# Will this change to a Trainium2 kernel pass its check?

The kernel runs 3 model parts in a row (lintf, moonenc, read2) on the 8 cores of one Trainium2 chip. It is written with Tile and Bass and kept as a source tree under src/, which a build step joins into one file. The check builds it, runs it in the instruction-level simulator with the race detector on, and compares the outputs with a reference. The source before the change passes.

## The change

~~~diff
--- a/src/lintf/finish.py
+++ b/src/lintf/finish.py
@@ -1,4 +1,3 @@
-from src.common import warm
 from src.common.arena import PSUM
 from src.common.core import Alu, counts, touch, whole
 from src.common.products import product, row_of_ones
@@ -19,12 +18,11 @@
     done = {}
     with k.tc.tile_critical(name="lintf_finish", done=done):
         touch(k.nc.vector, t.y0[0])
-        warm.inline(k, 2, 8)
         total(k, t, 0, 0, BANK).then_inc(k.mm, 1)
         k.nc.tensor.nop().then_inc(k.pace, 1)
         k.nc.vector.wait_ge(k.mm, 1)
         add(k, t, 0, 0, BANK).then_inc(k.mm_d, 1)
         counts(done, (k.mm, 1))
-        done[(k.mm_d, 1)] = [t.y0[0], t.part[0], t.res, k.const.ones, k.const.b_mdown, k.const.ident, k.banks[BANK], k.banks[2]]
+        done[(k.mm_d, 1)] = [t.y0[0], t.part[0], t.res, k.const.ones, k.const.b_mdown, k.const.ident, k.banks[BANK]]
         whole(done)
 
--- a/src/lintf/layer.py
+++ b/src/lintf/layer.py
@@ -3,7 +3,7 @@
 from src.lintf import attend, fold, mlp, outproj
 from src.lintf import finish as last
 from src.lintf import rest as other
-from src.lintf.config import FIRST, WIDTH
+from src.lintf.config import FIRST, OWN, WIDTH
 def attend_and_share(k, t):
     attend.run(k, t)
     with exchange.open_(k, 1, t.mixA) as cc:
@@ -40,9 +40,8 @@
         send_tiles(k, cc, t.part[1], t.yq)
 def total(k, t):
     other.total(k, t)
-def keep_rows(k, t):
-    rows = k.nc.dram_tensor("y0_mine", [96, 1024], BF)
-    for y0, cols in zip(t.y0, (slice(0, FIRST), slice(FIRST, WIDTH))):
-        k.nc.sync.dma_start(out=rows[:, cols], in_=y0[:])
+def keep_rows(k, t, c, rows=None):
+    rows = rows or k.nc.dram_tensor("y0_mine", [OWN, WIDTH], BF)
+    k.nc.sync.dma_start(out=rows[:, (slice(0, FIRST), slice(FIRST, WIDTH))[c]], in_=t.y0[c][:])
     return rows
 
--- a/src/read2/plan.py
+++ b/src/read2/plan.py
@@ -36,8 +36,8 @@
         ("tiny", "moon", 36192, (128, 4), F32),
         ("ms", "moon", 36224, (128, 1), F32),
         ("rstd", "moon", 36256, (128, 1), F32),
-        *((f"oA{g}", "moon", 41600 + 2304 * g, (128, 2, 576), BF) for g in range(4)),
-        ("stA", "moon", 50816, (128, 8, 2), F32),
+        *((f"oA{g}", "live", (2560, 4864, 17952, 20256)[g], (128, 2, 576), BF) for g in range(4)),
+        ("stA", "live", 7168, (128, 8, 2), F32),
         ("res", "mail", 0, (128, 576), BF),
     ])
     t.oA = [getattr(t, f"oA{g}") for g in range(4)]
--- a/src/read2/table.py
+++ b/src/read2/table.py
@@ -3,24 +3,24 @@
 def flip(k, t, q, b, base):
     if b >= 4:
         k.nc.tensor.wait_ge((k.flip_a, k.flip_d)[b % 2], b // 2 - 1)
-    bank = k.half(base + b % 4)
+    bank = k.banks[base + b % 4]
     for kk in range(4):
-        put = k.nc.tensor.transpose(bank[:, 128 * kk:128 * kk + 128], t.tab[q][:, b, 128 * kk:128 * kk + 128], k.const.ident[:])
+        put = k.nc.tensor.matmul(bank[:, 128 * kk:128 * kk + 128], t.tab[q][:, b, 128 * kk:128 * kk + 128], k.const.ident[:], start=True, stop=True)
     put.then_inc(k.flip, 1)
 def keep(k, t, q, b, base):
     engine, event = ((k.nc.scalar, k.flip_a), (k.nc.vector, k.flip_d))[b % 2]
     engine.wait_ge(k.flip, b + 1)
-    src = k.half(base + b % 4)[:, :512].rearrange("p (k v) -> p k v", k=4)
+    src = k.banks[base + b % 4].rearrange("p (k v) -> p k v", k=4)
     (engine.tensor_copy if b % 2 else engine.copy)(t.wide[q][:, :, 128 * b:128 * b + 128], src).then_inc(event, 1)
 def last(k, t, q, base):
-    nc, bank = k.nc, k.half(base)
+    nc, bank = k.nc, k.banks[base]
     nc.tensor.wait_ge(k.flip_a, 3)
     for b in range(4):
         for g in range(2):
-            put = nc.tensor.transpose(bank[64 * g:64 * g + 64, 128 * b:128 * b + 128], t.tab[q][:, 4 * g + b, 512:], k.const.ident[:])
+            put = nc.tensor.matmul(bank[64 * g:64 * g + 64, 128 * b:128 * b + 128], t.tab[q][:, 4 * g + b, 512:], k.const.ident[:], start=True, stop=True)
     put.then_inc(k.flip, 1)
     nc.scalar.wait_ge(k.flip, 9)
-    nc.scalar.copy(t.last[q][:], bank[:, :512]).then_inc(k.flip_a, 1)
+    nc.scalar.copy(t.last[q][:], bank[:]).then_inc(k.flip_a, 1)
 def run(k, t, q):
     done, b, base = {}, k.banks, PSUM["table"][0]
     with k.tc.tile_critical(name=f"table{q}", done=done):
--- a/src/schedule.py
+++ b/src/schedule.py
@@ -41,24 +41,25 @@
     table.run(k, rt, 3)
     n = weights.run("load_moon1", n, up1, pace=4)
     moonenc.attend_and_share(k, mt, 0, 4)
+    y0 = lintf.keep_rows(k, lt, 0)
     table.run(k, rt, 4)
     moonenc.finish(k, mt, 0, 0, lintf.rest(k, lt, 3, 4, 2))
-    n = weights.run("load_table0", n, moonenc_plan.qkvo_loads(mt, ins, 1) + tables[:1] + tables[5:], pace=5)
+    n = weights.run("load_table0", n, moonenc_plan.qkvo_loads(mt, ins, 1) + tables[:1] + tables[5:] + read2_plan.mlp_loads(rt, ins), pace=5)
     moonenc.enter_and_share(k, mt, 1, mt.x, lintf.rest(k, lt, 7, 5, 1))
     table.run(k, rt, 0)
     moonenc.attend_and_share(k, mt, 1, 4, lambda: lintf.share_rest(k, lt))
+    read2.clear(k, rt)
     table.run(k, rt, 5)
-    n = weights.run("load_read", n, dn1 + read2_plan.mlp_loads(rt, ins) + tables[1:2], pace=7)
+    n = weights.run("load_table1", n, dn1 + tables[1:2], pace=7)
     moonenc.finish(k, mt, 1, 0, read2.fold(k, rt))
     read2.enter_and_share(k, rt, mt.x)
-    lintf.total(k, lt)
-    y0 = lintf.keep_rows(k, lt)
-    read2.clear(k, rt)
     moonenc.round_rows(k, mt)
     read2.gate_and_share(k, rt)
     table.run(k, rt, 1)
     read2.sum_and_share(k, rt)
+    lintf.total(k, lt)
+    y0 = lintf.keep_rows(k, lt, 1, y0)
     halves = [(y0[:, 512 * c:512 * c + 512], outs[0][:, 512 * c:512 * c + 512]) for c in range(2)]
-    read2.read_and_share(k, rt, halves, (mt.y1[:], outs[1]), 7)
+    read2.read_and_share(k, rt, halves, (mt.y1[:], outs[1]), 3)
     read2.finish(k, rt, outs[2], 30)
 
~~~

## Review

The diff moves the oA and stA tiles, splits keep_rows, shifts lintf.total later and changes table transposes to matmuls. What does src/schedule.py set as the full order around these calls?

~~~text
$ cat -n src/schedule.py | sed -n '1,75p'
1	from src.common import constants, core, norms, own, stream
2	from src.lintf import fold
3	from src.lintf import layer as lintf
4	from src.lintf import plan as lintf_plan
5	from src.moonenc import layer as moonenc
6	from src.moonenc import plan as moonenc_plan
7	from src.read2 import layer as read2
8	from src.read2 import plan as read2_plan
9	from src.read2 import table
10	def run(tc, ins, outs):
11	    k = core.Core(tc)
12	    k.const, k.norm, k.own = constants.place(k), norms.place(k), own.place(k)
13	    lt, mt, rt = lintf_plan.place(k), moonenc_plan.place(k), read2_plan.place(k)
14	    with tc.manual_schedule():
15	        program(k, lt, mt, rt, ins, outs)
16	    k.close()
17	def program(k, lt, mt, rt, ins, outs):
18	    weights = stream.Stream(k)
19	    tables = read2_plan.table_loads(rt, ins)
20	    n = weights.run("load_first", 0, lintf_plan.first_loads(lt, ins), queues=lintf_plan.FIRST_QUEUES)
21	    norms.prepare(k)
22	    constants.prepare(k)
23	    fold.selectors(k, lt)
24	    own.prepare(k)
25	    (early, down), small = lintf_plan.later_loads(lt, ins), constants.late_loads(k.const, ins) + moonenc_plan.angle_loads(mt, ins)
26	    n = weights.run("load_lintf", n, early + small + moonenc_plan.qkvo_loads(mt, ins, 0))
27	    lintf.attend_and_share(k, lt)
28	    constants.turn_late(k)
29	    lintf.project_and_share(k, lt)
30	    lintf.fold_up(k, lt)
31	    moonenc.heads(k, mt)
32	    moonenc.tables(k, mt)
33	    (up0, dn0), (up1, dn1) = (moonenc_plan.mlp_loads(mt, ins, l) for l in range(2))
34	    n = weights.run("load_down", n, down + tables[2:3], pace=1)
35	    n = weights.run("load_moon0", n, up0 + tables[3:4], pace=2)
36	    lintf.expand_and_share(k, lt, 8)
37	    table.run(k, rt, 2)
38	    lintf.finish(k, lt)
39	    n = weights.run("load_table3", n, dn0 + tables[4:5], pace=3)
40	    moonenc.enter_and_share(k, mt, 0, lt.y0[0], lintf.rest(k, lt, 0, 3, 4, mt.x))
41	    table.run(k, rt, 3)
42	    n = weights.run("load_moon1", n, up1, pace=4)
43	    moonenc.attend_and_share(k, mt, 0, 4)
44	    table.run(k, rt, 4)
45	    moonenc.finish(k, mt, 0, 0, lintf.rest(k, lt, 3, 4, 2))
46	    n = weights.run("load_table0", n, moonenc_plan.qkvo_loads(mt, ins, 1) + tables[:1] + tables[5:], pace=5)
47	    moonenc.enter_and_share(k, mt, 1, mt.x, lintf.rest(k, lt, 7, 5, 1))
48	    table.run(k, rt, 0)
49	    moonenc.attend_and_share(k, mt, 1, 4, lambda: lintf.share_rest(k, lt))
50	    table.run(k, rt, 5)
51	    n = weights.run("load_read", n, dn1 + read2_plan.mlp_loads(rt, ins) + tables[1:2], pace=7)
52	    moonenc.finish(k, mt, 1, 0, read2.fold(k, rt))
53	    read2.enter_and_share(k, rt, mt.x)
54	    lintf.total(k, lt)
55	    y0 = lintf.keep_rows(k, lt)
56	    read2.clear(k, rt)
57	    moonenc.round_rows(k, mt)
58	    read2.gate_and_share(k, rt)
59	    table.run(k, rt, 1)
60	    read2.sum_and_share(k, rt)
61	    halves = [(y0[:, 512 * c:512 * c + 512], outs[0][:, 512 * c:512 * c + 512]) for c in range(2)]
62	    read2.read_and_share(k, rt, halves, (mt.y1[:], outs[1]), 7)
63	    read2.finish(k, rt, outs[2], 30)
~~~

The change also reworks table.flip and table.last. What does src/read2/table.py order around their banks?

~~~text
$ cat -n src/read2/table.py | sed -n '1,60p'
1	from src.common.arena import PSUM
2	from src.common.core import counts, whole
3	def flip(k, t, q, b, base):
4	    if b >= 4:
5	        k.nc.tensor.wait_ge((k.flip_a, k.flip_d)[b % 2], b // 2 - 1)
6	    bank = k.half(base + b % 4)
7	    for kk in range(4):
8	        put = k.nc.tensor.transpose(bank[:, 128 * kk:128 * kk + 128], t.tab[q][:, b, 128 * kk:128 * kk + 128], k.const.ident[:])
9	    put.then_inc(k.flip, 1)
10	def keep(k, t, q, b, base):
11	    engine, event = ((k.nc.scalar, k.flip_a), (k.nc.vector, k.flip_d))[b % 2]
12	    engine.wait_ge(k.flip, b + 1)
13	    src = k.half(base + b % 4)[:, :512].rearrange("p (k v) -> p k v", k=4)
14	    (engine.tensor_copy if b % 2 else engine.copy)(t.wide[q][:, :, 128 * b:128 * b + 128], src).then_inc(event, 1)
15	def last(k, t, q, base):
16	    nc, bank = k.nc, k.half(base)
17	    nc.tensor.wait_ge(k.flip_a, 3)
18	    for b in range(4):
19	        for g in range(2):
20	            put = nc.tensor.transpose(bank[64 * g:64 * g + 64, 128 * b:128 * b + 128], t.tab[q][:, 4 * g + b, 512:], k.const.ident[:])
21	    put.then_inc(k.flip, 1)
22	    nc.scalar.wait_ge(k.flip, 9)
23	    nc.scalar.copy(t.last[q][:], bank[:, :512]).then_inc(k.flip_a, 1)
24	def run(k, t, q):
25	    done, b, base = {}, k.banks, PSUM["table"][0]
26	    with k.tc.tile_critical(name=f"table{q}", done=done):
27	        for n in range(8):
28	            flip(k, t, q, n, base)
29	            keep(k, t, q, n, base)
30	        last(k, t, q, base)
31	        counts(done, (k.flip, 9))
32	        done[(k.flip_a, 5)] = [t.tab[q], k.const.ident, t.wide[q], t.last[q], *b[base:base + 4]]
33	        done[(k.flip_d, 4)] = [t.wide[q], b[base + 1], b[base + 3]]
34	        whole(done)
~~~

The change puts oA0 to oA3 and stA into the live region. Which tiles in src/ are placed in live, and where is the region itself defined?

~~~text
$ grep -rnE '"live"' src
src/common/arena.py:10:    "live": (186944, 25888),
src/moonenc/plan.py:14:        ("pT", "live", 0, (128, 4608), BF),
src/moonenc/plan.py:15:        ("turn", "live", 0, (96, 4, 8, 16, 2), F32),
src/moonenc/plan.py:16:        ("out", "live", 4096, (52, 8, 3, 96), BF),
src/moonenc/plan.py:17:        ("vB", "live", 4608, (52, 768), BF),
src/moonenc/plan.py:18:        ("gT", "live", 0, (128, 13, 96), BF),
src/moonenc/plan.py:19:        ("got", "live", 17952, (128, 8, 3, 96), BF),
src/moonenc/plan.py:23:        ("mix", "live", 9216, (128, 6, 52), BF),
src/moonenc/plan.py:24:        ("mixT", "live", 9856, (52, 8, 96), BF),
src/moonenc/plan.py:25:        ("hd_k", "live", 9216, (96, 8, 52), BF),
src/moonenc/plan.py:26:        ("hd_q", "live", 10048, (96, 8, 52), BF),
src/moonenc/plan.py:27:        ("mixA", "live", 11392, (52, 8, 96), BF),
src/moonenc/plan.py:28:        ("h", "live", 12928, (96, 416), BF),
src/moonenc/plan.py:29:        ("hT", "live", 24896, (128, 4, 96), BF),
src/moonenc/plan.py:30:        ("x", "live", 22848, (96, 416), F32),
src/moonenc/plan.py:31:        ("nm", "live", 24512, (128, 6), BF),
src/moonenc/plan.py:32:        ("inv", "live", 24544, (128, 6), F32),
src/moonenc/plan.py:33:        ("tab", "live", 24576, (96, 2, 16, 2), F32),
src/moonenc/plan.py:34:        ("raw", "live", 22848, (128, 6, 2, 16), BF),
src/moonenc/plan.py:35:        ("y1", "live", 12928, (96, 416), BF),
src/lintf/plan.py:26:        ("sT", "live", 0, (128, 6, 2, 256), BF),
src/lintf/plan.py:27:        ("qkT", "live", 6144, (128, 3, 768), BF),
src/lintf/plan.py:28:        *((f"yp{i}", "live", 2048 * i, (128, 416), BF) for i in range(6)),
src/lintf/plan.py:31:        ("mix", "live", 13856, (128, 6, 128), BF),
src/lintf/plan.py:34:        ("res", "live", 13856, (96, 1024), F32),
src/lintf/plan.py:36:        ("h2", "live", 19616, (96, 1024), BF),
~~~

The change loads read2's mlp weights earlier, at load_table0. Which tiles in src/ are placed in the moon region?

~~~text
$ grep -rnE '"moon"' src
src/common/arena.py:7:    "moon": (9792, 66560),
src/moonenc/plan.py:4:    rows = [(f"w_{n}{l}", "moon", 3328 * j, (KP, 4, 416), BF) for j, n in enumerate("qkv") for l in range(2)]
src/moonenc/plan.py:5:    rows += [(f"w_o{l}", "moon", 9984, (52, 8, 416), BF) for l in range(2)]
src/moonenc/plan.py:9:            (f"w_up{l}", "moon", at, (KP + 1, 4, 1664), BF),
src/moonenc/plan.py:10:            (f"w_dn{l}", "moon", at + 13312, (128, 13, 416), BF),
src/moonenc/plan.py:11:            (f"b_dn{l}", "moon", at + 24128, (1, 416), BF),
src/moonenc/plan.py:13:    return k.arena.place_all("moon", rows + [
src/read2/plan.py:8:        ("P", "moon", 0, (128, 3, 512), BF),
src/read2/plan.py:9:        ("PT", "moon", 3072, (128, 3, 4, 128), BF),
src/read2/plan.py:10:        ("acc", "moon", 6144, (128, 576), F32),
src/read2/plan.py:13:        ("diag", "moon", 9600, (128, 8, 128), BF),
src/read2/plan.py:14:        ("w_gu", "moon", 16640, (128, 5, 2, 192), BF),
src/read2/plan.py:15:        ("w_dn", "moon", 20480, (96, 2, 640), BF),
src/read2/plan.py:16:        ("x2", "moon", 23040, (16, 640), BF),
src/read2/plan.py:17:        ("sg", "moon", 24320, (128, 192), F32),
src/read2/plan.py:18:        ("hid", "moon", 25088, (128, 192), BF),
src/read2/plan.py:19:        ("hidT", "moon", 25472, (96, 2, 128), BF),
src/read2/plan.py:22:        ("xK", "moon", 27424, (128, 5, 128), BF),
src/read2/plan.py:23:        ("sq", "moon", 28704, (128, 5, 128), BF),
src/read2/plan.py:25:        ("yA", "moon", 31264, (128, 8, 5, 16), BF),
src/read2/plan.py:26:        ("z", "moon", 32544, (128, 5, 16), F32),
src/read2/plan.py:29:        ("hf", "moon", 34304, (128, 6, 128), BF),
src/read2/plan.py:30:        ("mx", "moon", 35840, (128, GROUPS), F32),
src/read2/plan.py:31:        ("sums", "moon", 35904, (128, GROUPS), F32),
src/read2/plan.py:32:        ("neg", "moon", 35968, (128, 4), F32),
src/read2/plan.py:33:        ("alpha", "moon", 36000, (128, 4), F32),
src/read2/plan.py:34:        ("wt", "moon", 36128, (128, 8), F32),
src/read2/plan.py:35:        ("all", "moon", 36160, (128, 8), F32),
src/read2/plan.py:36:        ("tiny", "moon", 36192, (128, 4), F32),
src/read2/plan.py:37:        ("ms", "moon", 36224, (128, 1), F32),
src/read2/plan.py:38:        ("rstd", "moon", 36256, (128, 1), F32),
src/read2/plan.py:39:        *((f"oA{g}", "moon", 41600 + 2304 * g, (128, 2, 576), BF) for g in range(4)),
src/read2/plan.py:40:        ("stA", "moon", 50816, (128, 8, 2), F32),
src/lintf/plan.py:22:        ("w_dn", "moon", 54912, (128, 4, 1024), BF),
src/lintf/plan.py:25:        ("part0", "flip", 0, (96, 8, 416), BF), ("part1", "moon", 0, (96, 8, 608), BF),
src/lintf/plan.py:37:        ("y0_0", "mail", 0, (96, 416), BF), ("y0_1", "moon", 9984, (96, 608), BF),
~~~

The grep placed w_up of moonenc in moon at an offset named at, and w_dn and b_dn at at + 13312 and at + 24128. What offsets do the two layers take, and which tiles share live with the moved oA and stA?

~~~text
$ cat -n src/moonenc/plan.py | sed -n '1,56p'
1	from src.common.core import BF, F32
2	from src.moonenc.config import KP
3	def place(k):
4	    rows = [(f"w_{n}{l}", "moon", 3328 * j, (KP, 4, 416), BF) for j, n in enumerate("qkv") for l in range(2)]
5	    rows += [(f"w_o{l}", "moon", 9984, (52, 8, 416), BF) for l in range(2)]
6	    for l in range(2):
7	        at = 16640 + 24960 * l
8	        rows += [
9	            (f"w_up{l}", "moon", at, (KP + 1, 4, 1664), BF),
10	            (f"w_dn{l}", "moon", at + 13312, (128, 13, 416), BF),
11	            (f"b_dn{l}", "moon", at + 24128, (1, 416), BF),
12	        ]
13	    return k.arena.place_all("moon", rows + [
14	        ("pT", "live", 0, (128, 4608), BF),
15	        ("turn", "live", 0, (96, 4, 8, 16, 2), F32),
16	        ("out", "live", 4096, (52, 8, 3, 96), BF),
17	        ("vB", "live", 4608, (52, 768), BF),
18	        ("gT", "live", 0, (128, 13, 96), BF),
19	        ("got", "live", 17952, (128, 8, 3, 96), BF),
20	        ("kB", "flip", 51200, (128, 768), BF),
21	        ("qB", "flip", 52736, (128, 768), BF),
22	        ("V", "flip", 54304, (128, 6, 53), BF),
23	        ("mix", "live", 9216, (128, 6, 52), BF),
24	        ("mixT", "live", 9856, (52, 8, 96), BF),
25	        ("hd_k", "live", 9216, (96, 8, 52), BF),
26	        ("hd_q", "live", 10048, (96, 8, 52), BF),
27	        ("mixA", "live", 11392, (52, 8, 96), BF),
28	        ("h", "live", 12928, (96, 416), BF),
29	        ("hT", "live", 24896, (128, 4, 96), BF),
30	        ("x", "live", 22848, (96, 416), F32),
31	        ("nm", "live", 24512, (128, 6), BF),
32	        ("inv", "live", 24544, (128, 6), F32),
33	        ("tab", "live", 24576, (96, 2, 16, 2), F32),
34	        ("raw", "live", 22848, (128, 6, 2, 16), BF),
35	        ("y1", "live", 12928, (96, 416), BF),
36	    ])
37	def weight(t, name, l):
38	    return getattr(t, f"{name}{l}")
39	def qkvo_loads(t, ins, l):
40	    out = []
41	    for n in "kqv":
42	        w = weight(t, f"w_{n}", l)
43	        out.append((w, w[:], ins[f"moonenc_w_{n}"][l].rearrange("(p k) n -> p k n", p=KP)))
44	    w = weight(t, "w_o", l)
45	    return out + [(w, w[:], ins["moonenc_w_o"][l].rearrange("(h e) n -> e h n", h=8))]
46	def mlp_loads(t, ins, l):
47	    up, dn, bd = (weight(t, n, l) for n in ("w_up", "w_dn", "b_dn"))
48	    return [
49	        (up, up[:KP], ins["moonenc_w_up"][l].rearrange("(p k) n -> p k n", p=KP)),
50	        (up, up[KP:, 3, :], ins["moonenc_b_up"][l].rearrange("(o n) -> o n", o=1)),
51	    ], [
52	        (dn, dn[:], ins["moonenc_w_down"][l].rearrange("(k p) n -> p k n", p=128)),
53	        (bd, bd[:], ins["moonenc_b_down"][l].rearrange("(o n) -> o n", o=1)),
54	    ]
55	def angle_loads(t, ins):
56	    return [(t.raw, t.raw[:, :, j, :], ins[n].rearrange("(i p) n -> p i n", p=128)) for j, n in enumerate(("moonenc_cos", "moonenc_sin"))]
~~~

src/read2/table.py imports counts and whole from src/common/core.py. What are k.banks, k.half, touch, counts and whole?

~~~text
$ cat -n src/common/core.py | sed -n '1,38p'
1	from concourse import mybir
2	from src.common import arena
3	BF, F32 = mybir.dt.bfloat16, mybir.dt.float32
4	Act, Alu, AX = mybir.ActivationFunctionType, mybir.AluOpType, mybir.AxisListType
5	EVENTS = (
6	    "stat", "rsq", "shift", "scaled",
7	    "flip", "flip_a", "flip_d",
8	    "mm", "mm_a", "mm_d",
9	    "low", "exp", "top",
10	    "val", "val_a",
11	    "score", "score_a", "score_d",
12	    "pv", "pv_d", "pv_a",
13	    "e0", "e1", "e2", "e3",
14	)
15	class Core:
16	    def __init__(self, tc):
17	        self.tc, self.nc = tc, tc.nc
18	        nc = self.nc
19	        self.arena = arena.Arena(nc)
20	        self.pairs = [nc.alloc_psum_tensor(f"pair{b}", [128, 1024], F32) for b in range(arena.PAIRED // 2)]
21	        single = [nc.alloc_psum_tensor(f"bank{b}", [128, 512], F32) for b in range(arena.PAIRED, arena.BANKS)]
22	        self.banks = [pair[:, 512 * h:512 * h + 512] for pair in self.pairs for h in range(2)] + [one[:] for one in single]
23	        for name in EVENTS:
24	            setattr(self, name, tc.alloc_semaphore(name))
25	        self.pace = tc.alloc_semaphore("pace")
26	    def half(self, b):
27	        return self.banks[b].bitcast(BF)
28	    def close(self):
29	        self.arena.close()
30	def counts(done, *pairs):
31	    for event, count in pairs:
32	        done.setdefault((event, count), [])
33	def whole(done):
34	    for event, tensors in done.items():
35	        handles = {str(one.name): one for one in (getattr(t, "tensor", t) for t in tensors)}
36	        done[event] = [one[:] for one in handles.values()]
37	def touch(engine, *tensors):
38	    engine.clobber_nop([engine.lower_ap(getattr(t, "tensor", t)[:]) for t in tensors])
~~~

The diff shifts lintf.total later, and src/lintf/layer.py hands total to src/lintf/rest.py. Which banks, tiles and semaphores does total use there?

~~~text
$ cat -n src/lintf/rest.py | sed -n '1,42p'
1	from src.common import warm
2	from src.common.arena import PSUM
3	from src.common.core import counts, touch, whole
4	from src.common.products import product
5	from src.lintf import finish
6	from src.lintf.config import FIRST, HALF
7	BANKS = PSUM["lintf.rest"]
8	class Groups:
9	    def __init__(self, k, t, first, count, idle, x=None):
10	        self.k, self.t, self.first, self.x, self.count, self.idle = k, t, first, x, count, idle
11	    def fill(self):
12	        k, t = self.k, self.t
13	        for m in range(self.count):
14	            i, h = divmod(self.first + m, 2)
15	            bank, cols = k.banks[BANKS[m % 2]][:, :HALF], slice(FIRST + HALF * h, FIRST + HALF * h + HALF)
16	            if m >= 2:
17	                k.nc.tensor.wait_ge(k.e3, m - 1)
18	            product(k, bank, [(t.hidT[:, kk, i, :], t.w_dn[:, kk, cols]) for kk in range(4)]).then_inc(k.e2, 1)
19	            k.nc.scalar.wait_ge(k.e2, m + 1)
20	            k.nc.scalar.copy(t.yq[i][:, HALF * h:HALF * h + HALF], bank).then_inc(k.e3, 1)
21	        warm.inline(k, PSUM["idle"], self.idle)
22	    def after(self):
23	        if self.x is not None:
24	            self.k.nc.scalar.copy(self.x[:], self.t.y0[0][:]).then_inc(self.k.e1, 1)
25	    def end(self, done):
26	        k, t = self.k, self.t
27	        counts(done, (k.e2, self.count))
28	        tiles = {(self.first + m) // 2 for m in range(self.count)}
29	        done[(k.e3, self.count)] = [t.hidT, t.w_dn, *(t.yq[i] for i in sorted(tiles)), *(k.banks[b] for b in BANKS)]
30	        if self.x is not None:
31	            done[(k.e1, 1)] = [self.x, t.y0[0]]
32	def total(k, t):
33	    done = {}
34	    with k.tc.tile_critical(name="lintf_rest", done=done):
35	        touch(k.nc.vector, t.y0[1])
36	        for h in range(2):
37	            finish.total(k, t, 1, h, BANKS[h]).then_inc(k.mm, 1)
38	            k.nc.vector.wait_ge(k.mm, h + 1)
39	            finish.add(k, t, 1, h, BANKS[h]).then_inc(k.mm_d, 1)
40	        counts(done, (k.mm, 2))
41	        done[(k.mm_d, 2)] = [t.y0[1], t.part[1], t.res, k.const.ones, k.const.b_mdown, k.const.ident, *(k.banks[b] for b in BANKS)]
42	        whole(done)
~~~

Total now stays pending through enter, gate and sum: which lines of src/read2 use the tiles lying over part1 and y0_1 or the moved ones?

~~~text
$ grep -rnE 't\.(P|PT|acc|diag|hf|oA|stA|w_gu|w_dn|x2|o|st)\b' src/read2
src/read2/layer.py:25:    with exchange.open_(k, 5 + len(t.oA), t.stA, *t.oA, slot, room) as cc:
src/read2/layer.py:28:        exchange.to_first(k, cc, ((4,), (t.stA,), t.st), (range(5, 5 + len(t.oA)), t.oA, t.o))
src/read2/readout.py:14:        nc.vector.tensor_scalar(t.hf[:, kk, :], t.xK[:, kk, :], gain[:, kk:kk + 1], None, op0=Alu.mult).then_inc(k.e3, 1)
src/read2/readout.py:17:        put = nc.vector.tensor_scalar(t.hf[rows, 4 + g, :], t.xK[rows, 4, :], gain[rows, 4:5], None, op0=Alu.mult)
src/read2/readout.py:27:        k.nc.tensor.matmul(out, t.hf[:, kk, :], t.wide[q][:, kk, GROUP * g:GROUP * g + GROUP], start=kk == 0, stop=False)
src/read2/readout.py:30:    k.nc.tensor.matmul(out, t.hf[:, 4 + g, :], t.last[q][:], start=False, stop=True).then_inc(k.score, 1)
src/read2/readout.py:50:    softmax.weights(k, t.P[:, n % 3, :], k.banks[LOGITS[n % 4]], t.rstd[:], t.neg[:, c:c + 1], t.sums[:, n:n + 1]).then_inc(k.exp, 1)
src/read2/readout.py:56:        put = k.nc.tensor.transpose(k.half(FLIP[n % 2])[:, 128 * v:128 * v + 128], t.P[:, n % 3, 128 * v:128 * v + 128], k.const.ident[:])
src/read2/readout.py:62:    k.nc.vector.tensor_copy(t.PT[:, n % 3].rearrange("p v t -> p (v t)"), k.half(FLIP[n % 2])[:, :512]).then_inc(k.flip_d, 1)
src/read2/readout.py:71:            put = k.nc.tensor.matmul(k.banks[bank][:, :cols.stop - cols.start], t.PT[:, n % 3, v, :], t.tab[q][:, 4 * g + v, cols],
src/read2/readout.py:81:        put = nc.vector.scalar_tensor_tensor(t.st[:, 1:2], t.st[:, 1:2], t.alpha[:, c:c + 1], t.tiny[:, c:c + 1], op0=Alu.mult, op1=Alu.add)
src/read2/readout.py:83:        put = nc.vector.tensor_reduce(t.st[:, 1:2], new, axis=AX.X, op=Alu.add)
src/read2/readout.py:85:        put = nc.vector.tensor_scalar(t.st[:, 0:1], t.neg[:, c:c + 1], -1.0, None, op0=Alu.mult)
src/read2/readout.py:91:        src, dst = k.banks[bank][:, :cols.stop - cols.start], (t.o if last else t.acc)[:, cols]
src/read2/readout.py:93:            put = nc.vector.scalar_tensor_tensor(dst, t.acc[:, cols], t.alpha[:, c:c + 1], src, op0=Alu.mult, op1=Alu.add)
src/read2/readout.py:101:        touch(k.nc.vector, t.xK, t.hf, t.mx, t.neg, t.PT, t.acc, t.o)
src/read2/readout.py:102:        touch(k.nc.scalar, t.sq, t.P, t.sums, t.alpha)
src/read2/readout.py:152:    done[(k.val, 4)] = [t.st]
src/read2/readout.py:154:        t.o, t.hA, t.xK, t.hf, *t.wide, *t.last, *t.tab, t.mx, t.neg, t.P, t.PT, t.sums, t.alpha, t.acc, t.tiny, k.const.cols, k.const.ident, *b, *more,
src/read2/merge.py:9:        for one in t.oA:
src/read2/merge.py:11:        k.nc.gpsimd.memset(t.hf[:, KT - 1:, :], 0.0)
src/read2/merge.py:12:        k.nc.gpsimd.memset(t.stA[:], 1.0).then_inc(k.e0, 1)
src/read2/merge.py:13:        done[(k.e0, 1)] = [*t.oA, t.stA, t.hf]
src/read2/merge.py:17:    softmax.lowest(k, t.tiny[:, 0:1], t.stA[:, :, 0]).then_inc(k.e0, 1)
src/read2/merge.py:19:    softmax.weights(k, t.wt[:], t.stA[:, :, 0], 1.0, t.tiny[:, 0:1]).then_inc(k.e1, 1)
src/read2/merge.py:21:    nc.vector.tensor_tensor(t.all[:], t.wt[:], t.stA[:, :, 1], op=Alu.mult)
src/read2/merge.py:31:        flips.gain_out(nc.vector, t.diag[:, r, :], k.const.ident[:], t.all[:, r:r + 1]).then_inc(k.e2, 1)
src/read2/merge.py:32:        flips.gain_out(nc.scalar, t.diag[:, r + 1, :], k.const.ident[:], t.all[:, r + 1:r + 2]).then_inc(k.mm_a, 1)
src/read2/merge.py:36:        touch(nc.vector, t.tiny, t.wt, t.all, t.diag, t.res)
src/read2/merge.py:37:        touch(nc.scalar, t.wt, t.diag, t.res)
src/read2/merge.py:43:                put = nc.tensor.matmul(b[bank][:, :last - first], t.diag[:, r, :], t.oA[r // 2][:, r % 2, first:last], start=r == 0, stop=r == 7)
src/read2/merge.py:50:        done[(k.mm_a, 5)] = [t.res, *t.oA, t.stA, t.tiny, t.wt, t.all, t.diag, k.const.ident, b[2], b[BANKS[0]], b[BANKS[1]]]
src/read2/gate.py:15:            n, w = rows_of(kk), t.w_gu[:, kk].rearrange("p j n -> p (j n)")
src/read2/gate.py:19:        done[(self.k.e3, 1)] = [self.t.w_gu, self.k.const.cols]
src/read2/gate.py:29:        put = nc.tensor.matmul(ps[:, :2 * HID], t.xK[:n, kk, :], t.w_gu[:n, kk].rearrange("p j n -> p (j n)"), start=kk == 0, stop=kk == KT - 1)
src/read2/gate.py:47:        put = product(k, out, [(t.w_dn[:, m, 128 * kk:128 * kk + 128], t.hidT[:, m, :]) for m in range(2)])
src/read2/gate.py:68:        done[(k.pv_d, 1)] = [t.yT, t.xA, t.xK, t.w_gu, t.sg, t.hid, t.hidT, k.const.ident, b[0], b[2], b[3], *more]
src/read2/gate.py:69:        done[(k.pv, 2)] += [t.w_dn]
src/read2/plan.py:43:    t.oA = [getattr(t, f"oA{g}") for g in range(4)]
src/read2/plan.py:51:        out.append((t.w_gu, t.w_gu[:, :4, j, :], src[:512].rearrange("(k p) n -> p k n", p=128)))
(49 lines in all)
~~~

It is still open which moonenc lines write the live tiles after the clear moves ahead of finish for layer 1. Which lines of src/moonenc use got, out, gT, pT, vB, turn, mix, mixA and y1?

~~~text
$ grep -rnE 't\.(got|out|gT|pT|vB|turn|mix|mixT|mixA|y1|hd_k|hd_q)\b' src/moonenc
src/moonenc/tail.py:9:        touch(k.nc.scalar, t.hT, t.gT)
src/moonenc/tail.py:18:            t.x, t.h, t.hT, t.mixA, t.gT, *(weight(t, n, l) for n in ("w_up", "w_dn", "b_dn")), c.ident, c.late_f, c.ones, *b[:6], b[7], *more,
src/moonenc/layer.py:9:    with exchange.open_(k, 1, t.got) as cc:
src/moonenc/layer.py:11:        gain = exchange.scatter(cc, 0, t.got[:HEAD], t.out[:], "R e S n t -> S e R n t")
src/moonenc/layer.py:12:        exchange.arrived(cc, 0, gain, t.got)
src/moonenc/layer.py:17:        with exchange.open_(k, 1, t.mixA) as cc:
src/moonenc/layer.py:20:    with exchange.open_(k, 1, t.mixA) as cc:
src/moonenc/layer.py:24:    gain = exchange.scatter(cc, 0, t.mixA[:], t.mixT[:], "R e S t -> S e R t")
src/moonenc/layer.py:25:    exchange.arrived(cc, 0, gain, t.mixA)
src/moonenc/layer.py:29:    k.nc.vector.tensor_copy(t.y1[:], t.x[:])
src/moonenc/weigh.py:11:        put = k.nc.tensor.transpose(k.half(V_BANK)[:, HEAD * j:HEAD * j + HEAD], t.vB[:, 128 * j:128 * j + 128], k.const.ident[:HEAD, :HEAD])
src/moonenc/weigh.py:29:    softmax.weights(k, t.pT[:, 512 * n:512 * n + 512], k.banks[UNITS[n % 2]][:], SCALE).then_inc(k.exp, 1)
src/moonenc/weigh.py:35:    steps = [(t.pT[:, 128 * (TILES * i + j):128 * (TILES * i + j) + 128], t.V[:, j, :]) for j in range(TILES)]
src/moonenc/weigh.py:43:    softmax.divided(k, t.mix[:, first:first + count, :], ps[:, :, :HEAD], ps[:, :, HEAD], t.inv[:, first:first + count], [128, count, HEAD]).then_inc(k.pv_d, 1)
src/moonenc/weigh.py:47:        put = k.nc.tensor.transpose(k.half(BANKS[g])[:HEAD, 128 * n:128 * n + 128], t.mix[:, i, :], k.const.ident[:])
src/moonenc/weigh.py:52:    k.nc.scalar.copy(t.mixT[:].rearrange("p s t -> p (s t)")[:, first:first + width], k.half(BANKS[g])[:HEAD, :width]).then_inc(k.flip_a, 1)
src/moonenc/mlp.py:17:    k.nc.scalar.activation(t.gT[:, first:last, :].rearrange("p m t -> p (m t)"), k.banks[PSUM["moon.up"][g]][:, :OWN * (last - first)],
src/moonenc/mlp.py:33:            put = nc.tensor.matmul(out, t.gT[:, m, :], w[:, m, :], start=False, stop=m == 12)
src/moonenc/enter.py:23:    k.nc.scalar.copy(t.out[:, 4 * g:4 * g + 4, 2, :], src).then_inc(k.val_a, 1)
src/moonenc/enter.py:26:    hd, shape = (t.hd_k, t.hd_q)[n], [OWN, HEADS, TURN]
src/moonenc/enter.py:27:    by = [t.turn[:, 2 * n + j].rearrange("p h d e -> p h (d e)") for j in range(2)]
src/moonenc/enter.py:34:    cos, sin = t.turn[:, 2 * n], t.turn[:, 2 * n + 1]
src/moonenc/enter.py:41:    k.nc.scalar.copy((t.hd_k, t.hd_q)[n][:, :, TURN:], z[:, :, TURN:]).then_inc(k.exp, 1)
src/moonenc/enter.py:43:    hd = (t.hd_k, t.hd_q)[n]
src/moonenc/enter.py:51:    flips.copy_out(engine, t.out[:, :, n, :], src).then_inc(event, 1)
src/moonenc/enter.py:55:        touch(k.nc.vector, t.h, t.hT, t.turn, t.hd_k, t.out)
src/moonenc/enter.py:56:        touch(k.nc.scalar, t.hT, t.hd_k, t.out)
src/moonenc/enter.py:76:        done[(k.val_a, 2)] = [t.out, b[3], b[5], b[7]]
src/moonenc/enter.py:78:            t.out, rows, t.h, t.hd_k, t.hd_q, t.hT, t.tab, t.turn, weight(t, "w_k", l), weight(t, "w_q", l), weight(t, "w_v", l), c.ident, c.late_f, *b, *more,
src/moonenc/outproj.py:8:    product(k, k.banks[PSUM["moon.project"]][:OWN, :WIDTH], [(t.mixA[:, h, :], w[:, h, :]) for h in range(HEADS)]).then_inc(k.mm, 1)
src/moonenc/scores.py:6:    k.nc.vector.tensor_copy(t.qB[:HEAD].rearrange("p (r t) -> p r t", r=8), t.got[:HEAD, :, 1, :]).then_inc(k.e0, 1)
src/moonenc/scores.py:8:    for dst, n in ((t.kB, 0), (t.vB, 2)):
src/moonenc/scores.py:9:        k.nc.gpsimd.tensor_copy(dst[:HEAD].rearrange("p (r t) -> p r t", r=8), t.got[:HEAD, :, n, :]).then_inc(k.e1, 1)
src/moonenc/scores.py:17:        put = k.nc.tensor.matmul(out, t.qB[:, 128 * i:128 * i + 128], t.got[:, 4 * c:4 * c + 4, 0, :], start=True, stop=True)
src/moonenc/prepare.py:16:            nc.gpsimd.memset(t.got[rows, :, 0, :], 0.0).then_inc(k.e0, 1)
src/moonenc/prepare.py:19:        done[(k.e0, 3)] = [t.hT, t.got]
src/moonenc/attend.py:7:        touch(k.nc.vector, t.qB, t.nm, t.mix, t.inv)
src/moonenc/attend.py:8:        touch(k.nc.scalar, t.V, t.pT, t.mixT)
src/moonenc/attend.py:9:        touch(k.nc.gpsimd, t.kB, t.vB)
src/moonenc/attend.py:46:    done[(k.flip_a, 4)] = [t.mixT, t.got, t.qB, t.kB, t.vB, t.nm, t.mix, t.inv, t.V, t.pT, k.const.ident, *k.banks]
~~~

The sources do not show what start=True does to other columns of a bank, nor what done promises. Which pages in docs/ speak of start flags, of zeroing a bank, or of the done map?

~~~text
$ grep -rnE 'start=True|zero region|done=|shared_outs' docs
(library or docs, not printed)
~~~

The docs grep pointed to docs/trainium-docs/programming-models/02-tile.md lines 118 to 160 for sections, and to 02-psum.md lines 105 to 173, where a start flag clears bits and not data. What do those Tile lines promise on order between sections with done?

~~~text
$ cat -n docs/trainium-docs/programming-models/02-tile.md | sed -n '116,168p'
(library or docs, not printed)
~~~

The greps did not print tail.py's body. Does the check confirm that the moved tiles, clear, total, loads and table matmuls stay ordered and exact?

## Verdict

1. The change moves oA and stA to live, clears them before layer 1's finish, loads w_gu and w_dn early, delays lintf.total, splits keep_rows and turns table transposes into matmuls.
2. Live bytes: oA0 starts at 2560, gT ends at 2496; oA3 ends at 22560, x starts at 22848; oA2 starts at 17952, res ends at 17952. got, pT, vB and out overlap, but weigh.py, scores.py and enter.py use them before clear; where alloc_sbuf_tensor_at put two tensors on shared bytes under different names, Tile orders accesses to them outside a section's body and at its edges (02-tile.md 154).
3. w_gu and w_dn (moon 16640 to 23040) lie over w_up0, placed from 16640; load_table0 follows layer 0's finish, and tail.py 18 lists w_up.
4. part1 (moon 0 to 9728) now lives through gate and sum, and y0_1 (9984 to 11200) is written only by total after them; P, PT and acc are used in readout.py, diag in merge.py, both after total. res keeps its bytes.
5. Table: 4 times 128 float32 columns fill one bank; start clears bits, not data; products with ident are exact; the waits on flip_a and flip_d are unchanged.
6. The heaviest risk is the early clear over live memory; it likely comes out ordered. Open: tail.py's body and the collective's internals were not read.

Forecast: passes.

## The check

~~~text
tile_stack_lintf_moonenc_read2.py: 48 modules, 2030 lines
Relative error of output 0 in the simulator: 2.978e-03
Relative error of output 1 in the simulator: 3.473e-03
Relative error of output 2 in the simulator: 1.049e-02
1 passed
~~~

## What the pass rests on

The check passed with errors 2.978e-03, 3.473e-03 and 1.049e-02, so the moved tiles, clear, total and loads held. The safety weighs most on oA0 starting at live 2560, past gT's end at 2496. Does a start at 2304 make the merge read bytes that gT wrote last?

The clear now precedes layer 1's finish, whose mlp.py 17 writes gT at live 0 to 2496 (13 times 96 times 2 bytes). oA0 at 2560 stays clear of it. At 2304 the two share bytes 2304 to 2496. Tile likely orders the aliases, so no race is expected, but gT overwrites the cleared zeros. to_first refills oA0 on rank 0 of the group; the other cores keep gT's bytes, and merge.py 43 reads oA0 on them, which should raise the conflicting read check.

~~~diff
--- a/src/read2/plan.py
+++ b/src/read2/plan.py
@@ -36,7 +36,7 @@
         ("tiny", "moon", 36192, (128, 4), F32),
         ("ms", "moon", 36224, (128, 1), F32),
         ("rstd", "moon", 36256, (128, 1), F32),
-        *((f"oA{g}", "live", (2560, 4864, 17952, 20256)[g], (128, 2, 576), BF) for g in range(4)),
+        *((f"oA{g}", "live", (2304, 4864, 17952, 20256)[g], (128, 2, 576), BF) for g in range(4)),
         ("stA", "live", 7168, (128, 8, 2), F32),
         ("res", "mail", 0, (128, 576), BF),
     ])
~~~

Likely a bad read: the build should succeed, and the simulator should report a tensor-engine read of read_oA0 potentially conflicting with moon_gT in the merge, on one or more of workers 2 to 8, without a race or deadlock.

~~~text
tile_stack_lintf_moonenc_read2.py: 48 modules, 2030 lines
E   concourse.bass_interp.WorkerFailure: Worker process crashed during simulation: 2 (exit code 1), 3 (exit code 1), 4 (exit code 1), 5 (exit code 1), 6 (exit code 1), 7 (exit code 1), 8 (exit code 1)
E   Worker 2 raised RuntimeError: Attempt to read data for sbuf tensor timed_kernel/read_oA0_253 (id: 166) accessed memory that's potentially conflicting with
E     - timed_kernel/moon_gT_186 (debug: Some(OpDebugInfo(OpDebugInfoData { op_name: None, tensorizer_id: None, filename: Some("tile_stack_lintf_moonenc_read2.py"), lineno: Some(51), bass_funcname: Some("common_arena__Arena.place"), kernel_name: Some("test_tile_stack_lintf_moonenc_read2:timed_kernel"), 
E    [len(self.mem_ids) = 171]
E   caused by RuntimeError: in instruction I-5019: OpDebugInfo(OpDebugInfoData { op_name: None, tensorizer_id: None, filename: Some("tile_stack_lintf_moonenc_read2.py"), lineno: Some(1660), bass_funcname: Some("read2_merge__run"), kernel_name: Some("test_tile_stack_lintf_moonenc_read2:timed_kernel"), 
E   (The other workers' errors are in this exception's `raised`, and on stderr.)
1 failed
~~~

## Why

In src/schedule.py the changed kernel runs read2.clear before moonenc.finish for layer 1, and src/moonenc/mlp.py line 17 writes gT in that finish. The cleared oA0 survives it by placement: gT fills live bytes 0 to 2496 and oA0 starts at 2560. With oA0 at 2304 the run failed: worker 2 raised a read of read_oA0 potentially conflicting with moon_gT in read2_merge__run, and the printed lines name no race. The runs do not isolate the other moved tiles, the early w_gu and w_dn loads, the later lintf.total, the split keep_rows or the table matmuls, which only passed together.

In these runs, oA tiles cleared ahead of the merge held where no other tile written between clear and merge shared their bytes, and failed where gT did.

Read before the verdict: src/schedule.py:1-75, src/read2/table.py:1-60, src/moonenc/plan.py:1-56, src/common/core.py:1-38, src/lintf/rest.py:1-42, docs/trainium-docs/programming-models/02-tile.md:116-168.
